# Will this change to a Trainium2 kernel pass its check?

The kernel runs 3 model parts in a row (gemma, jetmoe, whisper) on the 8 cores of one Trainium2 chip. It is written with Tile and Bass and kept as a source tree under src/, which a build step joins into one file. The check builds it, runs it in the instruction-level simulator with the race detector on, and compares the outputs with a reference. The source before the change passes.

## The change

~~~diff
--- a/src/gemma/order.py
+++ b/src/gemma/order.py
@@ -159,12 +159,13 @@
         if t == 2:
             send_residual(k, 3)
         if t == 3:
+            finish(k, 0)
             finish(k, 1)
             k.ex_out.release(k.x1)
         yield
         run(products[t], 1)
-        if t > 1:
-            finish(k, 2 * t - 4)
+        if t == 3:
+            finish(k, 2)
         run(products[t])
     yield
     share(k, 3, "z")
--- a/src/jetmoe/order.py
+++ b/src/jetmoe/order.py
@@ -50,7 +50,6 @@
         pick_mine(k)
         weigh_rows(k)
     else:
-        sum_squares(k, 0)
         overflow_flag(k)
         weigh_turn(k)
         load_slots_in_use(k)
@@ -60,11 +59,12 @@
     transpose_half(k, b, 1, "scalar")
     gather_tile(k, b)
 def last_tiles(k):
-    sum_squares(k, 1)
-    norm_scales(k, 0)
+    sum_squares(k, 0)
     gather_tile(k, 2)
     transpose_half(k, 2, 0, "vector")
     transpose_half(k, 2, 1, "scalar")
+    sum_squares(k, 1)
+    norm_scales(k, 0)
     gather_tile(k, 3)
     for b in (2, 3):
         sum_squares(k, b)
--- a/src/schedule.py
+++ b/src/schedule.py
@@ -31,7 +31,6 @@
             jetmoe.load_routed(j, 1)
         else:
             jetmoe.route(j, t)
-    gemma.store(g, 0)
     run(tail, 1)
     jetmoe.tile_ahead(j, 0, between=lambda: run(tail, 1))
     jetmoe.tile_ahead(j, 1)
@@ -40,7 +39,7 @@
     jetmoe.last_tiles(j)
     run(tail)
     jetmoe.connect(j)
-    for t in (1, 2, 3):
+    for t in range(4):
         gemma.store(g, t)
     jetmoe.load_shared_down(j)
     jetmoe.load_routed(j, 3)
~~~

## Review

The diff moves finish(k, ...) calls in src/gemma/order.py around line 159, sum_squares in src/jetmoe/order.py, and gemma.store(g, 0) in src/schedule.py. This look reads around the first hunk: which function holds the loop over t, what are products, and where do the yields fall?

~~~text
$ cat -n src/gemma/order.py | sed -n '105,184p'
105	    u = [gate_up(k, 0, t, t) for t in range(NT)]
106	    run(u[0], 1)
107	    share(k, 2, "x")
108	    mlp_input(k, 2)
109	    run(u[0], 1)
110	    residual(k, 3)
111	    play((u[0], 1), (s[0], 1))
112	    share(k, 3, "x")
113	    mlp_input(k, 3)
114	    play((u[1], 1), s[0], u[0], (u[1], 1), (s[1], 1), (u[1], 1), s[1], u[1], (u[2], 3), (s[2], 1))
115	    k.ex.settle()
116	    k.ex_hid = Exchange(k.net, [tile[:] for tile in k.hid.values()], sends=12, lanes=5, stream="hid")
117	    load_gate_up(k, 2, None)
118	    k.free("wo")
119	    load_down(k, [("wo", 8)])
120	    send_hidden(k, 0, 0, 0)
121	    send_hidden(k, 0, 1, 1)
122	    play((u[3], 1), s[2], u[2])
123	    send_hidden(k, 0, 2, 2)
124	    play((u[3], 1), (s[3], 1), (u[3], 1), s[3], u[3])
125	    send_hidden(k, 0, 3, 3)
126	    k.free("w0")
127	    load_down(k, [("w0", 21)])
128	def other_groups(k):
129	    for n in range(NT, NG * NT):
130	        g, t = divmod(n, NT)
131	        if n >= len(k.hid_mine):
132	            k.ex_hid.release(k.hid_mine[n % len(k.hid_mine)])
133	        gate_up_pipeline(k, g, t, n)
134	        send_hidden(k, g, t, n)
135	        if n == 7:
136	            k.free("w1")
137	            load_down(k, [("w1", 7)])
138	            yield
139	def output(k, first):
140	    k.free("w2", "wr")
141	    k.y_mine = [k.tile("w2", f"y_mine{t}", [P, COLS]) for t in range(NT)]
142	    k.y_all = [k.tile("w2", f"y{t}", [P, N_CORES, COLS], at=GEMMA_Y[0] - GEMMA["w2"][0] + t * 2 * D) for t in range(NT)]
143	    k.zg = [k.tile("wr", f"zg{t}", [P, COLS], F32) for t in range(2)]
144	    k.zg += [k.tile("wr", "zg2", [P, COLS], F32, at=0), k.tile("wr", "zg3", [P, COLS])]
145	    k.zg_all = k.tile("wr", "zg_all", [P, N_CORES, COLS])
146	    k.row["z"], k.rows["z"] = (k.tile("wr", n, [P, P], F32) for n in ("row_z", "rows_z"))
147	    k.ex_out = Exchange(k.net, [tile[:] for tile in (*k.y_all, k.rows["z"], k.zg_all)], sends=9, lanes=9, stream="out")
148	    products = [down(k, t) for t in range(NT)]
149	    run(products[0], 1)
150	    k.hidden_sent = next(products[0])
151	    yield
152	    run(products[0])
153	    for t in (1, 2, 3):
154	        run(products[t], 1)
155	        share(k, t - 1, "z")
156	        if t == 1:
157	            k.ex_hid.settle()
158	            k.ex.settle()
159	        if t == 2:
160	            send_residual(k, 3)
161	        if t == 3:
162	            finish(k, 1)
163	            k.ex_out.release(k.x1)
164	        yield
165	        run(products[t], 1)
166	        if t > 1:
167	            finish(k, 2 * t - 4)
168	        run(products[t])
169	    yield
170	    share(k, 3, "z")
171	    send_unscaled(k, 3)
172	    yield
173	    yield from finish_here(k, 3, first)
174	    k.ex_out.settle()
175	def handed(k):
176	    return Handed([tile[:].rearrange("p r c -> p (r c)") for tile in k.y_all])
~~~

Lines 139-174 show that finish(k, 0) used to run at t == 2 and now runs at t == 3; zg2 is placed at offset 0 of wr, where zg0 may lie. This look asks which lines define finish, down, share, finish_here and store, and which lines use zg, y_mine and ex_out.

~~~text
$ grep -rnE 'def (finish|finish_here|down|share|store|send_unscaled|send_residual|residual|output|connect|last_tiles|sum_squares|norm_scales|tile|free|route|tile_ahead)\(|\bzg\b|y_mine|ex_out|hidden_sent|zg_all' src
src/jetmoe/dispatch.py:6:def sum_squares(k, b):
src/jetmoe/dispatch.py:10:def norm_scales(k, u):
src/jetmoe/order.py:38:def route(k, step):
src/jetmoe/order.py:57:def tile_ahead(k, b, between=lambda: None):
src/jetmoe/order.py:62:def last_tiles(k):
src/jetmoe/order.py:74:def connect(k):
src/jetmoe/combine.py:35:def store(k, b):
src/whisper/mlp.py:77:def down(k, dn):
src/whisper/order.py:57:def connect(k, handed):
src/whisper/project.py:12:def residual(k, res, bias, gain, name, more=None):
src/schedule.py:26:    jetmoe.prefetch(j, after=g.hidden_sent)
src/gemma/norm.py:15:def share(k, t, n):
src/gemma/norm.py:16:    i, exchange = "yxz".index(n), k.ex_out if n == "z" else k.ex
src/gemma/mlp.py:51:def down(k, t):
src/gemma/mlp.py:55:    weigh(k, t, "z", y[:], k.g_m2[:], k.zg[t][:])
src/gemma/mlp.py:56:def finish(k, t):
src/gemma/mlp.py:57:    add_residual(k, t, "z", k.y_mine[t][:], k.zg[t][:], k.x1[:, t, :])
src/gemma/mlp.py:58:    k.ex_out.gather(k.y_all[t][:], k.y_mine[t][:])
src/gemma/mlp.py:59:def send_residual(k, t):
src/gemma/mlp.py:60:    k.ex_out.gather(k.y_all[t][:], k.x1[:, t, :])
src/gemma/mlp.py:61:def send_unscaled(k, t):
src/gemma/mlp.py:62:    k.ex_out.gather(k.zg_all[:], k.zg[t][:])
src/gemma/mlp.py:63:def finish_here(k, t, first):
src/gemma/mlp.py:64:    y, zg = (tile[:].rearrange("p r c -> p (r c)") for tile in (k.y_all[t], k.zg_all))
src/gemma/mlp.py:68:            out=y[:, cols], in0=zg[:, cols], scalar=r, in1=y[:, cols], op0=ALU.mult, op1=ALU.add
src/gemma/mlp.py:71:def store(k, t):
src/gemma/order.py:139:def output(k, first):
src/gemma/order.py:141:    k.y_mine = [k.tile("w2", f"y_mine{t}", [P, COLS]) for t in range(NT)]
src/gemma/order.py:143:    k.zg = [k.tile("wr", f"zg{t}", [P, COLS], F32) for t in range(2)]
src/gemma/order.py:144:    k.zg += [k.tile("wr", "zg2", [P, COLS], F32, at=0), k.tile("wr", "zg3", [P, COLS])]
src/gemma/order.py:145:    k.zg_all = k.tile("wr", "zg_all", [P, N_CORES, COLS])
src/gemma/order.py:147:    k.ex_out = Exchange(k.net, [tile[:] for tile in (*k.y_all, k.rows["z"], k.zg_all)], sends=9, lanes=9, stream="out")
src/gemma/order.py:150:    k.hidden_sent = next(products[0])
src/gemma/order.py:163:            k.ex_out.release(k.x1)
src/gemma/order.py:174:    k.ex_out.settle()
src/gemma/oproj.py:12:def residual(k, t):
src/common/arena.py:32:    def tile(self, region, name, shape, dtype=BF16, at=None):
src/common/arena.py:47:    def free(self, *regions):
src/common/stream.py:86:    def store(self, pieces, queue=None):
~~~

The grep puts down at src/gemma/mlp.py:51, its weigh of zg[t] at line 55, finish at 56-58 and store at 71. This look asks at which yields of down the weigh of zg[2] stands relative to finish(k, 0), and what finish, send_residual, finish_here and store read and send.

~~~text
$ cat -n src/gemma/mlp.py | sed -n '24,80p'
24	def gate_up_pipeline(k, g, t, n):
25	    nc, names = k.nc, ("w_gate", "w_up")
26	    ps = {name: k.bank(name + "_piped", [P, 3, P], turn=n) for name in names}
27	    gate, gelu, up, h = k.gate, k.gelu[n % 2], k.up[n % 2], k.hid_mine[n % len(k.hid_mine)]
28	    pe, dve, act = range(3)
29	    read = [*(k.w_all[name, g] for name in names), *k.w_rest.values(), k.h_main[t], k.h_rest[t]]
30	    r2 = k.r2[:, t : t + 1, :].to_broadcast([P, 3, P])
31	    with k.sections.counted(f"gate_up{n}", "step", 3) as s:
32	        multiplied = []
33	        for name in names:
34	            for j in range(3):
35	                last = accumulate(nc, ps[name][:, j, :], operands(k, name, g, t, j))
36	            multiplied.append(s.mark(last, pe, read if multiplied else ()))
37	        s.wait(nc.vector, multiplied[0])
38	        scaled_gate = nc.vector.tensor_tensor(out=gate[:], in0=ps["w_gate"][:], in1=r2, op=ALU.mult)
39	        s.wait(nc.scalar, s.mark(scaled_gate, dve, [ps["w_gate"]]))
40	        activation = nc.scalar.activation(out=gelu[:], in_=gate[:], func=ACTF.Gelu_apprx_tanh)
41	        activated = s.mark(activation, act, [gate])
42	        s.wait(nc.vector, multiplied[1])
43	        scaled_up = nc.vector.tensor_tensor(out=up[:], in0=ps["w_up"][:], in1=r2, op=ALU.mult)
44	        s.wait(nc.vector, activated, s.mark(scaled_up, dve, [ps["w_up"], k.r2]))
45	        hidden = nc.vector.tensor_tensor(out=h[:], in0=gelu[:], in1=up[:], op=ALU.mult)
46	        s.mark(hidden, dve, [gelu, up, h])
47	def send_hidden(k, g, t, n):
48	    k.ex_hid.gather(k.hid[t, g][:], k.hid_mine[n % len(k.hid_mine)][:])
49	ORDER = [(r, g, j) for some in (range(6), (6, 7)) for g in range(NG) for r in some for j in range(3)]
50	SHARE_BEHIND, FINISH_BEHIND = 8, 60
51	def down(k, t):
52	    y = k.bank("y2", [P, COLS], turn=t)
53	    pairs = [(k.hid[t, g][:, r, j, :], k.w_down[9 * r + 3 * g + j]) for r, g, j in ORDER]
54	    yield from accumulate_in_parts(k.nc, y[:], pairs, (SHARE_BEHIND, FINISH_BEHIND))
55	    weigh(k, t, "z", y[:], k.g_m2[:], k.zg[t][:])
56	def finish(k, t):
57	    add_residual(k, t, "z", k.y_mine[t][:], k.zg[t][:], k.x1[:, t, :])
58	    k.ex_out.gather(k.y_all[t][:], k.y_mine[t][:])
59	def send_residual(k, t):
60	    k.ex_out.gather(k.y_all[t][:], k.x1[:, t, :])
61	def send_unscaled(k, t):
62	    k.ex_out.gather(k.zg_all[:], k.zg[t][:])
63	def finish_here(k, t, first):
64	    y, zg = (tile[:].rearrange("p r c -> p (r c)") for tile in (k.y_all[t], k.zg_all))
65	    r = scale(k, t, "z")
66	    for cols in (slice(0, first), slice(first, D)):
67	        k.last_finished = k.nc.vector.scalar_tensor_tensor(
68	            out=y[:, cols], in0=zg[:, cols], scalar=r, in1=y[:, cols], op0=ALU.mult, op1=ALU.add
69	        )
70	        yield
71	def store(k, t):
72	    for _, rank in k.net.peers.arms([SP]):
73	        if not rank:
74	            k.stream.store([(k.out[ts(t, P), :], k.y_all[t][:].rearrange("p r c -> p (r c)"))])
~~~

The grep also gave tile at src/common/arena.py:32 and free at line 47. This look asks where tile places a tile with at=0 against one without at, and whether overlapping tiles of a region get any dependency from the arena itself.

~~~text
$ cat -n src/common/arena.py | sed -n '1,70p'
1	from src.common.base import BF16, BYTES, F32, product
2	SBUF_BYTES = 212992
3	N_BANKS = 8
4	BANK_BYTES = 2048
5	def rounded(n, to=32):
6	    return (n + to - 1) // to * to
7	def overlap(a, b):
8	    return a[0] < b[0] + b[1] and b[0] < a[0] + a[1]
9	def check_apart(one, other):
10	    shared = [(a, b) for a in one for b in other if overlap(a, b)]
11	    assert not shared, shared
12	class Arena:
13	    def __init__(self, sbuf, psum):
14	        self.sbuf, self.psum, self.count = sbuf, psum, 0
15	    def place(self, name, shape, dtype, at):
16	        size = product(shape[1:]) * BYTES[dtype]
17	        assert 0 <= at and at + size <= SBUF_BYTES and at % 32 == 0, (name, at, size)
18	        return self.sbuf.tile(list(shape), dtype, name=name, offset=at)
19	    def bank(self, name, shape, dtype, bank):
20	        size = product(shape[1:]) * BYTES[dtype]
21	        assert bank * BANK_BYTES + size <= N_BANKS * BANK_BYTES, (name, bank, size)
22	        self.count += 1
23	        return self.psum.tile(list(shape), dtype, name=f"{name}_{self.count}", offset=bank * BANK_BYTES)
24	class Space:
25	    def __init__(self, arena, layer, regions, banks):
26	        self.arena, self.layer, self.regions, self.banks = arena, layer, regions, banks
27	        ranges = sorted(regions.values())
28	        for n, one in enumerate(ranges):
29	            check_apart([one], ranges[n + 1 :])
30	        assert sum(ranges[-1]) <= SBUF_BYTES, (layer, ranges[-1])
31	        self.used = dict.fromkeys(regions, 0)
32	    def tile(self, region, name, shape, dtype=BF16, at=None):
33	        first, size = self.regions[region]
34	        need = rounded(product(shape[1:]) * BYTES[dtype])
35	        if at is None:
36	            at = self.used[region]
37	            self.used[region] += need
38	        assert at + need <= size, (self.layer, region, name, at, need, size)
39	        return self.arena.place(f"{self.layer}_{name}", shape, dtype, first + at)
40	    def lay(self, owner, region, dtype=BF16, **shapes):
41	        for name, shape in shapes.items():
42	            if isinstance(shape, tuple):
43	                tiles = [self.tile(region, f"{name}{i}", shape[1], dtype) for i in range(shape[0])]
44	            else:
45	                tiles = self.tile(region, name, shape, dtype)
46	            setattr(owner, name, tiles)
47	    def free(self, *regions):
48	        for region in regions:
49	            self.used[region] = 0
50	    def bank(self, role, shape, dtype=F32, turn=0):
51	        banks = role if isinstance(role, int) else self.banks[role]
52	        if not isinstance(banks, int):
53	            banks = banks[turn % len(banks)]
54	        return self.arena.bank(f"{self.layer}_{role}", shape, dtype, banks)
~~~

Lines 143-144 with arena lines 35-39 put zg0 and zg2 both at offset 0 of wr, and mlp lines 51-57 show zg[2] written at the end of products[2], now before finish(k, 0) reads zg[0]. This look asks where the Tile library handles tiles placed with offset= that overlap.

~~~text
$ grep -rnE '[Oo]verlap.*(tile|slot|offset)|(tile|slot)s?.*overlap|[Dd]eadlock|stale|offset: int \| None|released_by|use.after|clobber' lib/concourse
(library or docs, not printed)
~~~

The matches name tile_scheduler.py lines 119-185 for a deadlock over parked instructions and slot waits. This look asks where the documentation states what an earlier tile and a later tile on overlapping offsets owe each other.

~~~text
$ grep -rnE 'offset=|[Oo]verlap.*tile|tile.*overlap|[Dd]eadlock|releas.*(tile|slot)|(tile|slot).*releas' docs
(library or docs, not printed)
~~~

The grep answers that docs/trainium-docs/programming-models/02-tile.md line 48 makes the first write of a tile wait for the last use of tiles that were written before it on those bytes, with limits at lines 61-65 and a deadlock case at line 62. This look asks whether the wait covers users of the earlier tile that are issued after the new write, and whether that makes a cycle.

~~~text
$ cat -n docs/trainium-docs/programming-models/02-tile.md | sed -n '46,90p'
(library or docs, not printed)
~~~

Line 48 states that a first write waits for the last use of earlier-written tiles on its bytes, and line 206 from the earlier grep says of a manual schedule that the build ends in a deadlock where an instruction needs a pool slot which nothing but a later instruction of its own engine frees. The definition of share points to src/gemma/norm.py. Which engines issue weigh's write of zg and add_residual's read of zg?

~~~text
$ cat -n src/gemma/norm.py | sed -n '1,60p'
1	from src.common.base import ALU, F32, P
2	from src.common.matmul import spread_row
3	from src.common.norms import rsqrt_of_shares, share_column, square_sum
4	from src.gemma.config import COLS, EPS, ROOT_D
5	def make_gain(k, name, raw, shape):
6	    gain = k.tile("keep", name, shape, F32)
7	    k.nc.vector.tensor_scalar_add(gain[:], raw, 1.0)
8	    return gain
9	def make_row_gain(k, name, i):
10	    ps = k.bank("gain", [P, COLS], turn=i)
11	    spread_row(k.nc, ps[:], k.g2_raw[:, i, :], k.const)
12	    return make_gain(k, name, ps[:], [P, COLS])
13	def own_squares(k, values, total):
14	    square_sum(k.nc, k.junk[:, 0 : values.shape[1]], values, total, scale=ROOT_D)
15	def share(k, t, n):
16	    i, exchange = "yxz".index(n), k.ex_out if n == "z" else k.ex
17	    rows = k.rows[n][32 * t : 32 * t + 8, :]
18	    row = k.row[n][32 * t : 32 * t + 1, :]
19	    k.last_row = share_column(k, exchange, k.shares[t][:, i : i + 1], row, rows, f"row_{n}", turn=t)
20	def scale(k, t, n):
21	    eight, i = slice(32 * t, 32 * t + 8), "yxz".index(n)
22	    r = k.r[t][:, 2 * i : 2 * i + 2]
23	    return rsqrt_of_shares(k, k.rows[n][eight, :], k.const.ones32[eight, 0:1], r, EPS, f"sum_{n}", turn=t)
24	def weigh(k, t, n, y, gain, out):
25	    i = "yxz".index(n)
26	    own_squares(k, y, k.shares[t][:, i : i + 1])
27	    k.nc.vector.tensor_tensor(out=out, in0=y, in1=gain, op=ALU.mult)
28	def add_residual(k, t, n, out, y, x):
29	    k.nc.vector.scalar_tensor_tensor(out=out, in0=y, scalar=scale(k, t, n), in1=x, op0=ALU.mult, op1=ALU.add)
~~~

Documentation line 206 ties the stop to the written order of a manual schedule. This look asks whether the kernel sets a manual schedule, where, and where weigh, add_residual and the sums of src/jetmoe are used or defined.

~~~text
$ grep -rnE 'manual_schedule|TileContext|reuse_waits|def (weigh|add_residual|scale|accumulate_in_parts|run|play)\(|sum_squares\(|norm_scales\(|squares|"wr"' src
src/jetmoe/dispatch.py:6:def sum_squares(k, b):
src/jetmoe/dispatch.py:10:def norm_scales(k, u):
src/jetmoe/order.py:11:    evacuate_gathered, gather_tile, norm_scales, slot_scales, slot_scales_prepare, sum_squares, transpose_half,
src/jetmoe/order.py:53:        sum_squares(k, 0)
src/jetmoe/order.py:63:    sum_squares(k, 1)
src/jetmoe/order.py:64:    norm_scales(k, 0)
src/jetmoe/order.py:70:        sum_squares(k, b)
src/jetmoe/order.py:73:    norm_scales(k, 1)
src/jetmoe/routed.py:12:    def run(self, order, before=()):
src/schedule.py:6:    with program.tc.manual_schedule():
src/gemma/norm.py:13:def own_squares(k, values, total):
src/gemma/norm.py:20:def scale(k, t, n):
src/gemma/norm.py:24:def weigh(k, t, n, y, gain, out):
src/gemma/norm.py:26:    own_squares(k, y, k.shares[t][:, i : i + 1])
src/gemma/norm.py:28:def add_residual(k, t, n, out, y, x):
src/gemma/order.py:140:    k.free("w2", "wr")
src/gemma/order.py:143:    k.zg = [k.tile("wr", f"zg{t}", [P, COLS], F32) for t in range(2)]
src/gemma/order.py:144:    k.zg += [k.tile("wr", "zg2", [P, COLS], F32, at=0), k.tile("wr", "zg3", [P, COLS])]
src/gemma/order.py:145:    k.zg_all = k.tile("wr", "zg_all", [P, N_CORES, COLS])
src/gemma/order.py:146:    k.row["z"], k.rows["z"] = (k.tile("wr", n, [P, P], F32) for n in ("row_z", "rows_z"))
src/gemma/plan.py:25:    k.w_rest = {name: k.tile("wr", f"{name}_rest", [P, 2, FC]) for name in ("w_gate", "w_up")}
src/gemma/oproj.py:6:from src.gemma.norm import add_residual, own_squares, scale, weigh
src/gemma/oproj.py:14:    own_squares(k, k.x1[:, t, :], k.shares[t][:, 1:2])
src/common/plan.py:10:    "wr": (101376, 9216),
src/common/steps.py:1:def run(steps, count=None):
src/common/steps.py:9:def play(*steps):
src/common/steps.py:21:    def run(self, names, load=1):
src/common/matmul.py:10:def accumulate_in_parts(nc, out, pairs, cuts):
~~~

Norm lines 27 and 29 show the write of zg and the read of zg both on nc.vector, and src/schedule.py line 6 opens manual_schedule. The grep gave run and accumulate_in_parts by file; this look asks how many yields accumulate_in_parts has, hence whether weigh of zg[2] is issued before t == 3.

~~~text
$ cat -n src/common/matmul.py | sed -n '1,30p'
1	from src.common.base import BF16, P
2	from src.common.evacuate import copy
3	def accumulate(nc, out, pairs, start=True, stop=True, raises=None, **how):
4	    pairs = list(pairs)
5	    for n, (lhsT, rhs) in enumerate(pairs):
6	        last = nc.tensor.matmul(out, lhsT, rhs, start=start and n == 0, stop=stop and n == len(pairs) - 1, **how)
7	        if raises is not None:
8	            raises[0].signal(last, *(raises[1] if n == len(pairs) - 1 else ()))
9	    return last
10	def accumulate_in_parts(nc, out, pairs, cuts):
11	    pairs, last = list(pairs), None
12	    for n, (lhsT, rhs) in enumerate(pairs):
13	        if n in cuts:
14	            yield last
15	        last = nc.tensor.matmul(out, lhsT, rhs, start=n == 0, stop=n == len(pairs) - 1)
16	def multiply_used(nc, out, lhsT, rhs, register, whole, **how):
17	    if not whole:
18	        out, rhs = out.shape_from_register(register), rhs.shape_from_register(register)
19	    return nc.tensor.matmul(out, lhsT, rhs, skip_group_check=True, **how)
20	def turn(nc, outs, blocks, ident, raises=None):
21	    for n, (out, block) in enumerate(zip(outs, blocks)):
22	        rows = block.shape[0]
23	        last = nc.tensor.transpose(out, block, ident[0:rows, 0:rows])
24	        if raises is not None:
25	            raises[0].signal(last, *(raises[1] if n == len(outs) - 1 else ()))
26	    return last
27	def multiply_out(k, engine, out, role, pairs, turns=0):
28	    ps = k.bank(role, list(out.shape), turn=turns)
29	    last = accumulate(k.nc, ps[:], pairs)
30	    copy(k.nc, engine, out, ps[:])
~~~

This look on src/common/steps.py, which the grep named, asks what run(products[t]) without a count and run(products[t], 1) advance, so that the position of weigh against finish(k, 0) is settled for t == 2.

~~~text
$ cat -n src/common/steps.py | sed -n '1,22p'
1	def run(steps, count=None):
2	    while count is None or count > 0:
3	        try:
4	            next(steps)
5	        except StopIteration:
6	            return
7	        if count is not None:
8	            count -= 1
9	def play(*steps):
10	    for step in steps:
11	        if callable(step):
12	            step()
13	        elif isinstance(step, tuple):
14	            run(*step)
15	        else:
16	            run(step)
17	class Background:
18	    def __init__(self, k, units, conflicts):
19	        self.k, self.units, self.conflicts = k, units, conflicts
20	        self.copy_out, self.pending, self.loads = None, "", []
21	    def run(self, names, load=1):
22	        for name in names.split():
~~~

The diff also moves gemma.store(g, 0) later and moves jetmoe sums past gather_tile and transpose_half. This look at src/schedule.py asks in which order output, jetmoe steps and the stores are issued under manual_schedule at line 6.

~~~text
$ cat -n src/schedule.py | sed -n '1,60p'
1	from src.common.steps import run
2	from src.gemma import order as gemma
3	from src.jetmoe import order as jetmoe
4	from src.whisper import order as whisper
5	def run_layers(program):
6	    with program.tc.manual_schedule():
7	        g, j, w = gemma.Gemma(program), jetmoe.Jetmoe(program), whisper.Whisper(program)
8	        gemma.attention(g)
9	        gemma.first_group(g)
10	        gemma_to_jetmoe(g, j)
11	        jetmoe.before_routed(j)
12	        jetmoe.routed(j)
13	        jetmoe_to_whisper(j, w)
14	        whisper.self_attention(w)
15	        whisper.self_output(w)
16	        whisper.cross_attention(w)
17	        whisper.cross_mixing(w)
18	        whisper.cross_output(w, stores=lambda: jetmoe.collected(j))
19	def gemma_to_jetmoe(g, j):
20	    mlp, tail = gemma.other_groups(g), gemma.output(g, first=jetmoe.D)
21	    run(mlp, 1)
22	    jetmoe.begin(j)
23	    run(mlp)
24	    jetmoe.route(j, 0)
25	    run(tail, 1)
26	    jetmoe.prefetch(j, after=g.hidden_sent)
27	    jetmoe.receive(j, gemma.handed(g))
28	    for t in range(3):
29	        run(tail, 1)
30	        if t == 0:
31	            jetmoe.load_routed(j, 1)
32	        else:
33	            jetmoe.route(j, t)
34	    gemma.store(g, 0)
35	    run(tail, 1)
36	    jetmoe.tile_ahead(j, 0, between=lambda: run(tail, 1))
37	    jetmoe.tile_ahead(j, 1)
38	    run(tail, 1)
39	    jetmoe.load_routed(j, 2, after=g.last_finished)
40	    jetmoe.last_tiles(j)
41	    run(tail)
42	    jetmoe.connect(j)
43	    for t in (1, 2, 3):
44	        gemma.store(g, t)
45	    jetmoe.load_shared_down(j)
46	    jetmoe.load_routed(j, 3)
47	def jetmoe_to_whisper(j, w):
48	    head, tail = whisper.prepare(w), jetmoe.combine(j)
49	    run(head, 1)
50	    run(tail, 1)
51	    head.send(j.rows_sent)
52	    run(tail)
53	    run(head)
54	    jetmoe.fallback(j)
55	    whisper.connect(w, jetmoe.handed(j))
56	    jetmoe.open_root(j)
57	    w.drips += jetmoe.collections(j)
~~~

Lines 50 and 54 of src/gemma/mlp.py hand accumulate_in_parts two cuts, and run without a count exhausts products[2] inside iteration t == 2, so weigh of zg2 precedes finish(k, 0) on nc.vector. The schedule lines give the order of calls but not whether route or later gathers read y_all[0] or write near the delayed store; that and the delayed jetmoe sums stay open. What does the check report for the zg0 and zg2 order?

## Verdict

1. The change delays finish(k, 0) from t == 2 to t == 3, moves jetmoe sum_squares and norm_scales, and delays gemma.store(g, 0).
2. src/gemma/order.py line 140 frees wr. Line 143 then puts zg0 at offset 0 (arena lines 35-37), and line 144 puts zg2 there with at=0. Both have shape [P, COLS] in F32, so they share every byte.
3. The read of zg0 is scalar_tensor_tensor in norm line 29, on nc.vector. The write of zg2 is tensor_tensor in norm line 27, on nc.vector, at mlp line 55. Two cuts give down two yields, so run(products[2]) at order line 168 issues that write in iteration t == 2.
4. Before: finish(k, 0) stood ahead of line 168 at t == 2, so zg0's last use preceded zg2's write.
5. Now: zg2's write precedes finish(k, 0). Tile makes the first write of a tile wait for the last use of tiles that were written before it on those bytes, and for zg2 that use is the later nc.vector instruction. src/schedule.py line 6 opens manual_schedule, so each engine keeps its written order. The write waits on an instruction behind it: a cycle, which the build likely reports as a deadlock.
6. Open: readers of y_all[0] in jetmoe.route, the bytes used by the moved jetmoe sums, and what the delayed store meets at its new place were not settled. The build would likely stop at step 5 before a run could show them.

Forecast: deadlock.

## The check

~~~text
tile_stack_gemma_jetmoe_whisper.py: 50 modules, 3099 lines
E   concourse.bass_interp.DeadlockException: Deadlock detected!
E   Tile jetmoe_ring9_2903 (needed by I-13156, InstRemoteWaitInc from src/common/sections.py:27) is waiting for a slot of tag 'offset=73728 bytes=8192 bufs=1 align_bytes=32' of pool 'sbuf' (bufs=1); live tiles on the bytes of that tag's free slots: gemma_hid30_1676, gemma_hid31_1677.
E   Tile gemma_zg2_3539 (needed by I-3870, InstTensorTensor from src/gemma/norm.py:27) is waiting for a slot of tag 'offset=101376 bytes=1152 bufs=1 align_bytes=32' of pool 'sbuf' (bufs=1); all of that tag's slots are held by gemma_zg0_3537.
E   Tile gemma_sum_z_113_3892 (needed by I-3893, InstMatmult from src/common/norms.py:31) is waiting for a slot of tag 'offset=14336 bytes=2048 bufs=1 align_bytes=32' of pool 'psum' (bufs=1); all of that tag's slots are held by gemma_sum_z_112_3885.
E   If the tiles on a line above must be live at the same time, raise bufs= for their tag or give some of them another tag.
E   If tiles on the same bytes must be live at the same time, give one of them other bytes, for example with offset= or a larger ring window.
Core 0 deadlocked waiting for tile slot jetmoe_ring9_2903 (space=SB, bytes=1048576, tag=Some("offset=73728 bytes=8192 bufs=1 align_bytes=32_sbuf_95")) in I-13156
Core 0 deadlocked waiting for tile slot gemma_zg2_3539 (space=SB, bytes=147456, tag=Some("offset=101376 bytes=1152 bufs=1 align_bytes=32_sbuf_95")) in I-3870
Core 0 deadlocked waiting for tile slot gemma_sum_z_113_3892 (space=PSUM, bytes=262144, tag=Some("offset=14336 bytes=2048 bufs=1 align_bytes=32_psum_98")) in I-3893
(cores stuck: [0]; every core's waits and its program are in check.log)
1 failed
~~~

## Finding the cause

The check reports that gemma_zg2, needed by I-3870 at src/gemma/norm.py line 27, waits for the bytes held by gemma_zg0; the zg0 cycle is confirmed, while the ring9 and sum_z waits are not yet explained. Which regions, sizes and tiles of the gemma layout could give zg2 bytes of its own?

~~~text
$ grep -rnE 'GEMMA|COLS|"w2"|"keep"|"hid"|"sum_z"|sum_\{n\}|NT\b.*=|^ +"[a-z0-9]+": \([0-9]+, [0-9]+\)' src
src/jetmoe/dispatch.py:12:        k.mean_square, k.rstd = (k.tile("keep", n, [P, TB], F32) for n in ("mean_square", "rstd"))
src/jetmoe/dispatch.py:38:    hi = k.tile("keep", "rs_hi", [P, TB])
src/jetmoe/dispatch.py:39:    lo = k.tile("keep", "rs_lo", [P, TB])
src/jetmoe/dispatch.py:47:    k.slot_rstd = k.tile("keep", "slot_rstd", [P, CAP], F32)
src/jetmoe/owners.py:26:    k.starts = k.tile("keep", "starts", [1, E + 1], I32)
src/jetmoe/owners.py:41:    k.mask_own = k.tile("keep", "mask_own", [OWN, E])
src/jetmoe/owners.py:44:    k.own_pos = k.tile("keep", "own_pos", [OWN, 2, E], F32)
src/jetmoe/owners.py:49:    ext = k.tile("keep", "ext", [OWN, E], F32)
src/jetmoe/owners.py:51:    loc = k.tile("keep", "loc", [OWN, E], F32)
src/jetmoe/owners.py:53:    r1 = k.tile("keep", "r1", [OWN, E], F32)
src/jetmoe/owners.py:55:    weight = k.tile("keep", "weight", [OWN, E], F32)
src/jetmoe/owners.py:57:    k.q = k.tile("keep", "q", [OWN, 2, E, 16])
src/jetmoe/owners.py:65:    k.weigh = k.tile("keep", "weigh", [P, 2, OWN])
src/jetmoe/fallback.py:14:    k.groups = k.tile("keep", "groups", [P, n])
src/jetmoe/fallback.py:17:    k.limit = k.tile("keep", "limit", [n, 1], F32)
src/jetmoe/fallback.py:22:    over = k.tile("keep", "over", [n, E + 1], F32)
src/jetmoe/fallback.py:25:    k.over = k.tile("keep", "over16", [n, 1])
src/jetmoe/fallback.py:31:    k.flag = k.tile("keep", "flag", [1, 1], I32)
src/jetmoe/fallback.py:40:        self.hid = tile("hid", "hid", [P, NF, P])
src/jetmoe/fallback.py:41:        self.hT = tile("hid", "hT", [P, ND, P])
src/jetmoe/fallback.py:42:        self.gates = tile("hid", "gates", [P, E])
src/jetmoe/fallback.py:43:        self.mine = tile("hid", "mine", [P, E], F32)
src/jetmoe/fallback.py:46:            setattr(self, n, tile("hid", n, [P, 1], F32))
src/jetmoe/plan.py:22:    lay("keep", sx=[P, D])
src/jetmoe/plan.py:23:    lay("keep", F32, sg_s=[P, FSL], sg_last=[P, FSL])
src/jetmoe/plan.py:24:    lay("keep", hs=(2, [P, FSL]), s_send=[P, TB, DSL], wsd=[P, FSJ, DSL])
src/jetmoe/plan.py:25:    k.junk = k.tile("keep", "junk", [P, D], at=KEEP_JUNK)
src/whisper/mlp.py:29:    k.hid = k.tile("work", "hid", [P, NM, T])
src/gemma/norm.py:4:from src.gemma.config import COLS, EPS, ROOT_D
src/gemma/norm.py:6:    gain = k.tile("keep", name, shape, F32)
src/gemma/norm.py:10:    ps = k.bank("gain", [P, COLS], turn=i)
src/gemma/norm.py:12:    return make_gain(k, name, ps[:], [P, COLS])
src/gemma/norm.py:23:    return rsqrt_of_shares(k, k.rows[n][eight, :], k.const.ones32[eight, 0:1], r, EPS, f"sum_{n}", turn=t)
src/gemma/config.py:3:NT = 4
src/gemma/config.py:7:COLS = D // N_CORES
src/gemma/mlp.py:3:from src.gemma.config import COLS, D, KD, NG
src/gemma/mlp.py:52:    y = k.bank("y2", [P, COLS], turn=t)
src/gemma/order.py:6:from src.common.plan import GEMMA, GEMMA_BANKS, GEMMA_Y
src/gemma/order.py:10:from src.gemma.config import COLS, D, KD, NG, NT
src/gemma/order.py:23:        super().__init__(program, "gemma", Space(program.arena, "gemma", GEMMA, GEMMA_BANKS))
(110 lines in all)
~~~

The grep for "wr" listed src/common/plan.py line 10 as the region (101376, 9216). This look reads the region table there: where do wr, w2 and keep lie, and where is y placed in them?

~~~text
$ cat -n src/common/plan.py | sed -n '1,60p'
1	from src.common.arena import check_apart
2	CONST = (210688, 2304)
3	GEMMA = {
4	    "h2": (0, 18432),
5	    "hid0": (18432, 18432),
6	    "hid1": (36864, 18432),
7	    "hid2": (55296, 18432),
8	    "hid3": (73728, 18432),
9	    "wo": (92160, 9216),
10	    "wr": (101376, 9216),
11	    "w0": (110592, 24576),
12	    "w1": (135168, 24576),
13	    "w2": (159744, 24576),
14	    "keep": (184320, 26368),
15	}
16	GEMMA_Y = (162176, 18432)
17	JETMOE = {
18	    "ring": (0, 90112),
19	    "hs_all": (90112, 11264),
20	    "mine2": (105472, 1024),
21	    "mine0": (159744, 1536),
22	    "xT": (110592, 16384),
23	    "recv": (126976, 8192),
24	    "rows": (135168, 8064),
25	    "ws": (143232, 11264),
26	    "early": (154496, 5248),
27	    "x": (162176, 18432),
28	    "late": (180608, 3712),
29	    "keep": (184320, 23808),
30	    "next": (208128, 2560),
31	}
32	DENSE = {"w": (110592, 24576), "hid": (143232, 11264), "x": (188416, 19712)}
33	WHISPER = {
34	    "remote": (0, 32768),
35	    "first": (32768, 57344),
36	    "memT": (90112, 15360),
37	    "late": (106496, 28672),
38	    "early": (135168, 8064),
39	    "wide": (143232, 15744),
40	    "work": (180608, 27520),
41	    "x": (208128, 2560),
42	}
43	GEMMA_BANKS = {
44	    "xT": (0, 1, 6), "rot": 7, "k": 2, "v": 3, "q": (4, 5),
45	    "scores": 6, "turned": 1, "mix": 7,
46	    "gain": (7, 2), "y": (2, 3), "row_y": 1, "row_x": 1, "sum_y": 0, "sum_x": 6, "x1T": 0, "r2": 6,
47	    "w_gate": (4, 2), "w_up": (5, 3),
48	    "w_gate_piped": (0, 2, 4), "w_up_piped": (1, 3, 5),
49	    "y2": (6, 5), "row_z": (0, 0, 0, 1), "sum_z": (7, 7, 7, 0),
50	}
51	DOWN_BANKS = ((0, 3), (3, 3), (6, 3), (9, 3), (12, 2), (14, 2))
52	CUT_BANKS = ({"vector": 0, "scalar": 1}, {"vector": 2, "scalar": 3}, {"vector": 4}, {"scalar": 5})
53	TURN_BANKS = ((6, 7), (6, 7), (0, 1), (4, 5))
54	SUM_BANKS = ({"vector": 2, "scalar": 3}, {"vector": 6, "scalar": 7}, {"vector": 6}, {"scalar": 7})
55	WHISPER_BANKS = {
56	    "b_qkv": 2, "columns": 5,
57	    "x_own": 3, "hT": (7, 5), "qk": 6, "v": 7, "qk_turned": 5, "qkc_turned": 7,
58	    "self_scores": (6, 5, 7), "self_P": 6, "self_mix": 5,
59	    "project": (5, 6), "gram": 7,
60	    "memT": (0, 1),
~~~

The grep for "wr" also listed src/gemma/plan.py line 25. This look reads the gemma plan: which tiles fill each region, and does any region have bytes left for a tile of 1152 bytes at the time of output?

~~~text
$ cat -n src/gemma/plan.py | sed -n '1,70p'
1	from functools import partial
2	from src.common.base import F32, N_CORES, P, ts
3	from src.gemma.config import COLS, D, FC, HD, KD, NT, T
4	def place_tiles(k):
5	    lay = partial(k.space.lay, k)
6	    lay("hid0", x=(NT, [P, D]))
7	    lay("hid1", xT=(2, [P, KD, 256]))
8	    lay("hid2", wq=[P, KD, HD], wk=[P, KD, P], wv=[P, KD, P])
9	    lay("hid3", mixT=(NT, [P, N_CORES, 2, P]))
10	    lay("wo", wo=[P, 16, COLS])
11	    lay("h2", h_main=(NT, [P, 16, P]), h_rest=(NT, [P, 2, P]))
12	    lay("w1", rot_raw=[P, 2, NT, P], g2_raw=[1, 2, COLS], cs=[P, 3, T], rot=[P, 2, NT, P])
13	    lay("w1", k_raw=(2, [P, 2, 256]), kT=(2, [P, 2, 256]), v=(2, [P, 2, 2, P]))
14	    lay("w1", tmp_k=(2, [P, 2, 256]), tmp_q=(2, [P, 2, P]), q_raw=(2, [P, 2, P]))
15	    lay("w2", k_mine=(2, [P, 256]), v_mine=(2, [P, 2, P]), qT=(NT, [P, 2, P]), mix=(NT, [P, 2, P]))
16	    lay("w2", F32, tanh=(2, [P, 384]), yg=(NT, [P, COLS]))
17	    lay("w2", p=(2, [P, 384]), pT=(2, [P, 384]), junk_x=[P, D])
18	    lay("keep", ga_raw=[P, KD], xs=[P, NT, COLS], gm_raw=[P, 2], gr_raw=[16, 2], junk=[P, COLS], x1=[P, NT, COLS])
19	    lay("keep", F32, sx=[P, NT], sx_eps=[P, NT], ra=[P, NT], r2=[P, NT, P], diag=[P, P], gate=[P, 3, P])
20	    lay("keep", F32, st=(2, [P, 8]), shares=(NT, [P, 8]), r=(NT, [P, 8]))
21	    lay("keep", x1T=(NT, [P, 2, P]), x1rT=(NT, [16, 2, P]), gelu=(2, [P, 3, P]), up=(2, [P, 3, P]))
22	    lay("keep", hid_mine=(5, [P, 3, P]))
23	    k.row = {n: k.tile("keep", f"row_{n}", [P, P], F32) for n in "yx"}
24	    k.rows = {n: k.tile("keep", f"rows_{n}", [P, P], F32) for n in "yx"}
25	    k.w_rest = {name: k.tile("wr", f"{name}_rest", [P, 2, FC]) for name in ("w_gate", "w_up")}
26	    for name in ("w_gate", "w_up"):
27	        gate_up_columns(k, name, 0)
28	def gate_up_columns(k, name, g):
29	    w = k.w_all[name, g] = k.tile(f"w{g}", f"{name}{g}", [P, 16, 384])
30	    k.w_main[name, g] = [w[:, :, ts(j, P)] for j in range(3)]
31	    return w
~~~

The diff moved sums in src/jetmoe/order.py, and what route reads was left open. This look asks what route, tile_ahead and last_tiles issue between the finish steps.

~~~text
$ cat -n src/jetmoe/order.py | sed -n '20,90p'
20	from src.jetmoe.plan import place_tiles
21	from src.jetmoe.route import make_constants, pick_mine, route_counts, route_positions, routing_products
22	from src.jetmoe.routed import gate_section, up_section, up_start_section
23	from src.jetmoe.shared import shared_activate, shared_gather_send, shared_products, shared_rows_exchange, shared_turn
24	class Jetmoe(Layer):
25	    def __init__(self, program):
26	        super().__init__(program, "jetmoe", Space(program.arena, "jetmoe", JETMOE, {}))
27	def begin(k):
28	    place_tiles(k)
29	    load_small(k)
30	    load_shared(k)
31	    make_constants(k)
32	def prefetch(k, after):
33	    load_routed(k, 0, after)
34	    k.nc.scalar.preload_act_table(ACTF.Silu)
35	    make_zeros(k, "late")
36	def receive(k, handed):
37	    k.x = handed.columns(D)
38	def route(k, step):
39	    if step == 0:
40	        route_counts(k)
41	        owned_mask(k)
42	        owner_totals(k)
43	        overflow_limits(k)
44	    elif step == 1:
45	        routing_products(k)
46	        route_positions(k)
47	        window_starts(k)
48	        overflow_counts(k)
49	        owned_positions(k)
50	        pick_mine(k)
51	        weigh_rows(k)
52	    else:
53	        overflow_flag(k)
54	        weigh_turn(k)
55	        load_slots_in_use(k)
56	def tile_ahead(k, b, between=lambda: None):
57	    transpose_half(k, b, 0, "vector")
58	    between()
59	    transpose_half(k, b, 1, "scalar")
60	    gather_tile(k, b)
61	def last_tiles(k):
62	    sum_squares(k, 0)
63	    gather_tile(k, 2)
64	    transpose_half(k, 2, 0, "vector")
65	    transpose_half(k, 2, 1, "scalar")
66	    sum_squares(k, 1)
67	    norm_scales(k, 0)
68	    gather_tile(k, 3)
69	    for b in (2, 3):
70	        sum_squares(k, b)
71	    for h in range(2):
72	        transpose_half(k, 3, h, "vector")
73	    norm_scales(k, 1)
74	def connect(k):
75	    remote = [k.hs_all[:], k.sx[0:OWN, :], k.x_next[:], *(tile[:] for tile in k.y_recv)]
76	    k.ex = Exchange(k.net, remote, sends=3 + len(BATCHES) + 2, lanes=len(BATCHES) + 1)
77	def before_routed(k):
78	    shared_products(k, 0)
79	    hs = [shared_activate(k, 0)]
80	    shared_products(k, 1)
81	    slot_scales_prepare(k)
82	    slot_scales(k)
83	    hs.append(shared_activate(k, 1))
84	    evacuate_gathered(k, (ND - 1,))
85	    shared_products(k, 2)
86	    shared_turn(k, 0, hs[0])
87	    evacuate_gathered(k, range(0, 4))
88	    shared_turn(k, 1, hs[1])
89	    hs.append(shared_activate(k, 2))
90	    evacuate_gathered(k, range(4, BLOCKS_BEFORE))
~~~

The plan gives wr 9216 bytes. There zg3 and zg2 can change places, since zg3 is written after t == 3's finish(k, 0). The jetmoe steps call dispatch. Which tiles do sum_squares, norm_scales and gather_tile use?

~~~text
$ cat -n src/jetmoe/dispatch.py | sed -n '1,60p'
1	from src.common.base import ALU, BF16, F32, P, ts
2	from src.common.evacuate import copy, scaled_blocks, split_in_two
3	from src.common.matmul import accumulate, turn
4	from src.common.norms import rsqrt_by_power, square_sum
5	from src.jetmoe.config import CAP, D, EPS, ND, PER_BANK, STRIDE, TB
6	def sum_squares(k, b):
7	    if b == 0:
8	        k.ssq = k.tile("early", "ssq", [P, TB], F32)
9	    square_sum(k.nc, k.junk[:], k.x[b][:], k.ssq[:, b : b + 1])
10	def norm_scales(k, u):
11	    if u == 0:
12	        k.mean_square, k.rstd = (k.tile("keep", n, [P, TB], F32) for n in ("mean_square", "rstd"))
13	    two = ts(u, TB // 2)
14	    k.nc.gpsimd.tensor_scalar(k.mean_square[:, two], k.ssq[:, two], 1.0 / D, EPS, ALU.mult, ALU.add)
15	    rsqrt_by_power(k.nc, k.rstd[:, two], k.mean_square[:, two], k.const)
16	def x_blocks(k, b):
17	    return k.x[b][:].rearrange("p (q j) -> p j q", j=ND)
18	def transpose_half(k, b, h, engine):
19	    js, place = ts(h, ND // 2), k.bank((0, 7)[h], [P, ND // 2, P], BF16)
20	    blocks = x_blocks(k, b)[:, js, :]
21	    k.last_turned = turn(
22	        k.nc, [place[:, j, :] for j in range(ND // 2)], [blocks[:, j, :] for j in range(ND // 2)], k.const.ident
23	    )
24	    scaled_blocks(k.nc, engine, k.xT[:, js, ts(b, P)], place[:], k.gT[:, js])
25	def gather_place(k, j):
26	    bank = k.ps[1 + j // PER_BANK]
27	    o = (j % PER_BANK) * STRIDE
28	    return bank[:, o : o + CAP]
29	def gather_tile(k, b):
30	    nc = k.nc
31	    for j in range(ND):
32	        nc.tensor.matmul(
33	            gather_place(k, j), x_blocks(k, b)[:, j, :], k.pick[:, b, :],
34	            start=b == 0 and j % PER_BANK == 0, stop=b == TB - 1, skip_group_check=True,
35	        )
36	def slot_scales_prepare(k):
37	    nc = k.nc
38	    hi = k.tile("keep", "rs_hi", [P, TB])
39	    lo = k.tile("keep", "rs_lo", [P, TB])
40	    split_in_two(nc, hi[:], lo[:], k.rstd[:])
41	    k.rs_wide = k.tile("late", "rs_wide", [P, 2, TB, P])
42	    for n, part in enumerate((hi, lo)):
43	        nc.vector.tensor_copy(k.rs_wide[:, n], part[:].rearrange("p (b o) -> p b o", o=1).to_broadcast([P, TB, P]))
44	def slot_scales(k):
45	    nc, out = k.nc, k.ps[6][:, 2 * STRIDE : 2 * STRIDE + CAP]
46	    accumulate(nc, out, [(k.rs_wide[:, n // TB, n % TB, :], k.pick[:, n % TB, :]) for n in range(2 * TB)])
47	    k.slot_rstd = k.tile("keep", "slot_rstd", [P, CAP], F32)
48	    copy(nc, "vector", k.slot_rstd[:], out)
49	def evacuate_gathered(k, js, signal=None):
50	    nc = k.nc
51	    for j in js:
52	        done = nc.vector.scalar_tensor_tensor(
53	            k.hT[:, j, :], gather_place(k, j), k.gT[:, j : j + 1], k.slot_rstd[:], ALU.mult, ALU.mult
54	        )
55	        if signal is not None:
56	            done.then_inc(signal, 1)
~~~

Lines 147 and 163 of src/gemma/order.py use Exchange with sends=9 and lanes=9 and release(k.x1). Where are Exchange, its gather, settle and release defined?

~~~text
$ grep -rnE 'class Exchange|def (gather|settle|release|share_column|rsqrt_of_shares|store|square_sum)\(|lanes' src/common
src/common/stream.py:86:    def store(self, pieces, queue=None):
src/common/steps.py:29:    def settle(self):
src/common/exchange.py:14:class Exchange:
src/common/exchange.py:15:    def __init__(self, net, buffers, sends, lanes, stream=None, tally=False):
src/common/exchange.py:17:        self.block = net.block(buffers, sends + lanes, stream)
src/common/exchange.py:19:        slots = list(self.cc.sems)[-(sends + lanes) :]
src/common/exchange.py:20:        self.arrivals, self.lanes, self.tally = slots[:sends], slots[sends:], tally
src/common/exchange.py:27:        lane = self.lanes.pop(0)
src/common/exchange.py:28:        self.lanes.append(lane)
src/common/exchange.py:53:    def gather(self, dst, src):
src/common/exchange.py:107:    def release(self, tile):
src/common/exchange.py:110:    def settle(self):
src/common/norms.py:4:def square_sum(nc, junk, values, total, scale=1.0):
src/common/norms.py:23:def share_column(k, exchange, column, row, rows, bank, turn=0):
src/common/norms.py:29:def rsqrt_of_shares(k, rows, ones, scratch, eps, bank, turn=0):
~~~

The grep gave lines 27-28 of src/common/exchange.py, where lanes pop and append in turn, gather at 53, release at 107. This look asks whether an arrival or lane is tied to the order of issue, and so whether share(2) ahead of finish(k, 0) matters.

~~~text
$ cat -n src/common/exchange.py | sed -n '14,93p'
14	class Exchange:
15	    def __init__(self, net, buffers, sends, lanes, stream=None, tally=False):
16	        self.tc, self.nc, self.peers = net.tc, net.nc, net.peers
17	        self.block = net.block(buffers, sends + lanes, stream)
18	        self.cc = self.block.__enter__()
19	        slots = list(self.cc.sems)[-(sends + lanes) :]
20	        self.arrivals, self.lanes, self.tally = slots[:sends], slots[sends:], tally
21	        self.unread = []
22	        self.to_root = []
23	        self.at_root = []
24	    def _lane(self, wanted=True):
25	        if not wanted:
26	            return None
27	        lane = self.lanes.pop(0)
28	        self.lanes.append(lane)
29	        while not self.tally and any(u[0] is lane for u in self.unread):
30	            self._settle_oldest()
31	        return lane
32	    def _close(self):
33	        if self.block is not None:
34	            self.block.__exit__(None, None, None)
35	            self.block = None
36	    def _sent(self, lane, count, sources):
37	        self._close()
38	        if lane is not None:
39	            self.unread.append((lane, count, sources))
40	    @property
41	    def last_send(self):
42	        return self.cc.last_trigger
43	    def everyone(self, dst, src, announce=True, lane=True, **pattern):
44	        arrived, lane = self.arrivals.pop(0), self._lane(lane)
45	        how = {} if lane is None else {"local_sem": lane}
46	        inc = self.cc.remote_dma_broadcast_einops(dst, src, remote_sem=arrived, **how, **pattern)
47	        self._sent(lane, self.nc.gpsimd.remote_dma_broadcast_local_sem_inc, [src])
48	        if announce:
49	            self.announce((arrived, inc, [dst]))
50	        return arrived, inc, [dst]
51	    def scatter(self, dst, src, pattern, **how):
52	        return self.everyone(dst, src, rearrange=pattern, **how)
53	    def gather(self, dst, src):
54	        free = " ".join("abcd"[: len(src.shape) - 1])
55	        return self.everyone(dst, src, repeat=f"R p {free} -> S p R {free}")
56	    def announce(self, arrival):
57	        sem, inc, buffers = arrival
58	        self.cc.wait_inc(sem, inc, acquire=buffers)
59	    def _transfer(self, to, mask, pieces, arrived):
60	        pieces = [([src], [bass.Dst(dst, rid=to.rid, pnc=to.pnc, write_sem=arrived.sem)]) for dst, src in pieces]
61	        return bass.RemoteDMATransfer(dma_engine_mask=mask, pieces=pieces, alu_op=bass.HOSTGEN_ALU_COPY)
62	    def pair(self, moves):
63	        arrived, lane = self.arrivals.pop(0), self._lane()
64	        share = EVERY_ENGINE // len(moves(0))
65	        for arm, rank in self.peers.arms():
66	            transfers = []
67	            for n, (flip, pieces) in enumerate(moves(rank % 2)):
68	                to, mask = self.peers.reach(arm, rank ^ flip)
69	                mine = sum(1 << e for e in range(n * share, (n + 1) * share))
70	                assert mask & mine == mine, (arm.logical, mask)
71	                transfers.append(self._transfer(to, mine, pieces, arrived))
72	            self.cc.remote_dma_fused(transfers, local_sem=lane)
73	        every = [piece for parity in range(2) for _, pieces in moves(parity) for piece in pieces]
74	        self._sent(lane, EVERY_ENGINE, [src for _, src in every])
75	        self.announce((arrived, EVERY_ENGINE, [dst for dst, _ in every]))
76	    def root(self, pieces, buffers, lane=True, own=False, wait=True):
77	        arrived, lane = self.arrivals.pop(0), self._lane(lane)
78	        if lane is not None:
79	            self.to_root.append((lane, [src for _, src in pieces(0)]))
80	        for arm, rank in self.peers.arms():
81	            to, mask = self.peers.reach(arm, 0)
82	            if rank or own:
83	                how = {} if lane is None else {"local_sem": lane}
84	                self.cc.remote_dma_fused([self._transfer(to, mask, pieces(rank), arrived)], **how)
85	            if not rank and wait:
86	                self._wait_at_root(arrived, own, mask, buffers)
87	        self._close()
88	        if not wait:
89	            self.at_root.append((arrived, own))
90	    def _wait_at_root(self, arrived, own, mask, buffers):
91	        increments = self.peers.root_increments + own * mask.bit_count()
92	        self.cc.wait_inc(arrived, increments, acquire=list(buffers))
93	    def root_arrived(self, buffers):
~~~

Dispatch line 8 allocates ssq in the region early when sum_squares(k, 0) is called, now after route(k, 2) and load_routed(j, 2). Which other tiles are placed in early or freed there?

~~~text
$ grep -rnE 'early|free\(|"late"|k\.ssq|last_finished|junk' src/jetmoe
src/jetmoe/dispatch.py:8:        k.ssq = k.tile("early", "ssq", [P, TB], F32)
src/jetmoe/dispatch.py:9:    square_sum(k.nc, k.junk[:], k.x[b][:], k.ssq[:, b : b + 1])
src/jetmoe/dispatch.py:14:    k.nc.gpsimd.tensor_scalar(k.mean_square[:, two], k.ssq[:, two], 1.0 / D, EPS, ALU.mult, ALU.add)
src/jetmoe/dispatch.py:41:    k.rs_wide = k.tile("late", "rs_wide", [P, 2, TB, P])
src/jetmoe/owners.py:9:        half = k.tile("early", f"{name}_{n}", [prod.shape[0], rows, n // 2], F32)
src/jetmoe/owners.py:15:    both = k.tile("early", "both", [P, 2, E], F32)
src/jetmoe/owners.py:18:    sums = k.tile("early", "sums", [P, 2], F32)
src/jetmoe/owners.py:20:    k.mine_total = k.tile("early", "mine_total", [P, 1])
src/jetmoe/owners.py:22:    k.own_before = k.tile("early", "own_before", [P, OWN])
src/jetmoe/fallback.py:37:        self.x, self.h, self.junk = (tile("x", n, [P, D]) for n in ("x", "h", "junk"))
src/jetmoe/fallback.py:58:    square_sum(nc, s.junk[:], s.x[:], s.ssq[:])
src/jetmoe/route.py:9:    k.space.lay(k, "early", lower=[P, P], before=[P, E + 1], pair=[P, OWN])
src/jetmoe/route.py:16:    index = k.tile("early", "index", [P, CAP], I32)
src/jetmoe/route.py:18:    k.iota1 = k.tile("early", "iota1", [P, CAP], F32)
src/jetmoe/route.py:20:    k.space.lay(k, "early", F32, peak=[P, 2 * E - 1], is_mine=[P, E])
src/jetmoe/route.py:26:    k.routed_to = k.tile("early", "mask", [P, TB, E], F32)
src/jetmoe/route.py:28:    run = k.earlier = k.tile("early", "run", [P, TB, E], F32)
src/jetmoe/route.py:33:    k.total = k.tile("early", "total", [P, E])
src/jetmoe/route.py:35:    k.gT = k.tile("early", "gT", [P, ND], F32)
src/jetmoe/route.py:50:    pos = k.tile("early", "pos", [P, TB, E], F32)
src/jetmoe/route.py:54:    k.pos1 = k.tile("early", "pos1", [P, TB, E], F32)
src/jetmoe/route.py:59:    prod = k.tile("early", "prod", [P, TB, E], F32)
src/jetmoe/route.py:61:    mine = k.tile("early", "mine", [P, TB], F32)
src/jetmoe/route.py:63:    k.pick = k.tile("early", "pick", [P, TB, CAP])
src/jetmoe/order.py:35:    make_zeros(k, "late")
src/jetmoe/plan.py:15:    k.free("xT", "ws")
src/jetmoe/plan.py:17:    k.free("x")
src/jetmoe/plan.py:25:    k.junk = k.tile("keep", "junk", [P, D], at=KEEP_JUNK)
src/jetmoe/plan.py:26:    lay("early", gates=[P, TB, E])
src/jetmoe/loads.py:16:    k.space.lay(k, "early", gT16=[P, ND], gates_own=[OWN, E])
~~~

The grep placed the stream's store at src/common/stream.py line 86, which gemma.store calls for y_all. This look asks what queue it uses.

~~~text
$ cat -n src/common/stream.py | sed -n '30,100p'
30	            if flight is not None and len(self.sent) >= flight:
31	                queue.wait_ge(*self.sent[-flight])
32	            at = ts(part, shape[0] // dmas)
33	            queue.dma_start(out=dst[:, at], in_=src[:, at]).then_inc(self.fed[i % n], 16)
34	            self.count[i % n] += 16
35	            self.sent.append((self.fed[i % n], self.count[i % n]))
36	        self.landed.append(self.sent[-1])
37	    def take(self, engine, i):
38	        engine.wait_ge(*self.landed[i])
39	        return self.slots[i % len(self.slots)]
40	    def next(self, n):
41	        return self.holding(self.issued, self.issued + n - 1)
42	    def holding(self, first, last):
43	        return [self.slots[i % len(self.slots)] for i in range(first, min(last + 1, first + len(self.slots)))]
44	class Reader:
45	    def __init__(self, ring, engine, signals, first, pieces, per_piece):
46	        self.ring, self.engine, self.signals, self.first = ring, engine, signals, first
47	        self.per_piece, self.left, self.taken = per_piece, [per_piece] * pieces, 0
48	    def block(self, n):
49	        piece, at = divmod(n, self.per_piece)
50	        while self.taken <= piece:
51	            self.ring.take(self.engine, self.first + self.taken)
52	            self.taken += 1
53	        slots = self.ring.slots
54	        return slots[(self.first + piece) % len(slots)][:, ts(at, P)]
55	    def used(self, n, instruction, *sems):
56	        piece = n // self.per_piece
57	        self.left[piece] -= 1
58	        self.signals.signal(instruction, *sems, *([] if self.left[piece] else [self.ring.freed]))
59	class Stream:
60	    def __init__(self, tc, sections):
61	        self.tc, self.nc, self.sections, self.turn = tc, tc.nc, sections, 0
62	    def load(self, name, loads, after=None, flight=SLOTS, **how):
63	        sync, landed = self.nc.sync, []
64	        with self.sections.counted(name, "load", SLOTS) as section:
65	            if after is not None:
66	                start_after(self.tc, section.marker, after)
67	            fed = [(ring, pieces) for ring, pieces in loads if isinstance(ring, Ring)]
68	            slots = fed and fed[0][0].next(sum(len(pieces) for _, pieces in fed))
69	            if slots:
70	                section.mark(sync.nop(), self._turn(), slots)
71	            for tiles, pieces in loads:
72	                for piece in pieces:
73	                    if isinstance(tiles, Ring):
74	                        tiles.issue(sync, *piece, **how)
75	                        continue
76	                    if len(landed) >= flight:
77	                        section.wait(sync, landed[-flight])
78	                    load = sync.dma_start(out=piece[0], in_=piece[1])
79	                    landed.append(section.mark(load, self._turn(), tiles, by=16))
80	    def _turn(self):
81	        n, self.turn = self.turn, (self.turn + 1) % SLOTS
82	        return n
83	    def aside(self, queue, pieces):
84	        for dst, src in pieces:
85	            queue.dma_start(out=dst, in_=src)
86	    def store(self, pieces, queue=None):
87	        for dst, src in pieces:
88	            (queue or self.nc.sync).dma_start(out=dst, in_=src)
89	    def behind(self, instruction, pieces):
90	        for n, (dst, src) in enumerate(pieces):
91	            load = self.nc.sync.dma_start(out=dst, in_=src)
92	            if n == 0:
93	                start_after(self.tc, load.ins, instruction)
94	    def one_by_one(self, pieces):
95	        return [lambda instruction, piece=piece: self.behind(instruction, [piece]) for piece in pieces]
~~~

Exchange lines 27-31 give each of the nine sends its own lane of nine, so share(k, 2) before finish(k, 0) settles none; the grep shows ssq among the early tiles and the store uses nc.sync behind load_routed. Exchange.release's body at line 107 was not in those lines and stays unread. Does the check pass when zg2 has own bytes and zg3 takes those of zg0?

The message names gemma_zg2, needed by the tensor_tensor at src/gemma/norm.py line 27, waiting for offset 101376, 1152 bytes, held by gemma_zg0. Lines 143-144 of src/gemma/order.py place both there. The change moved finish(k, 0), the last reader of zg0 through norm.py line 29, from t == 2 to t == 3, behind the write of zg2 that line 169 issues at t == 2. Both are on nc.vector under manual_schedule, so the write waits for an instruction behind it. The waits for ring9 and sum_z_113 likely follow from the stopped vector engine. The write of zg3 comes after the moved finish(k, 0), so zg3 can take zg0's bytes and zg2 its own. In wr: 3 * 1152 for zg0 to zg2, 8 * 576 for zg_all, 2 * 512 for row_z and rows_z, 9088 of 9216.

~~~diff
--- a/src/gemma/order.py
+++ b/src/gemma/order.py
@@ -140,8 +140,8 @@
     k.free("w2", "wr")
     k.y_mine = [k.tile("w2", f"y_mine{t}", [P, COLS]) for t in range(NT)]
     k.y_all = [k.tile("w2", f"y{t}", [P, N_CORES, COLS], at=GEMMA_Y[0] - GEMMA["w2"][0] + t * 2 * D) for t in range(NT)]
-    k.zg = [k.tile("wr", f"zg{t}", [P, COLS], F32) for t in range(2)]
-    k.zg += [k.tile("wr", "zg2", [P, COLS], F32, at=0), k.tile("wr", "zg3", [P, COLS])]
+    k.zg = [k.tile("wr", f"zg{t}", [P, COLS], F32) for t in range(3)]
+    k.zg.append(k.tile("wr", "zg3", [P, COLS], at=0))
     k.zg_all = k.tile("wr", "zg_all", [P, N_CORES, COLS])
     k.row["z"], k.rows["z"] = (k.tile("wr", n, [P, P], F32) for n in ("row_z", "rows_z"))
     k.ex_out = Exchange(k.net, [tile[:] for tile in (*k.y_all, k.rows["z"], k.zg_all)], sends=9, lanes=9, stream="out")
~~~

The build likely accepts the order, since the write of zg3 over zg0 at t == 3 comes after finish(k, 0) and zg2 has bytes of its own. The run then likely passes with outputs matching the reference; the body of release was not read.

~~~text
tile_stack_gemma_jetmoe_whisper.py: 50 modules, 3099 lines
Relative error of output 0 in the simulator: 7.891e-03
Relative error of output 1 in the simulator: 8.938e-03
Relative error of output 2 in the simulator: 1.002e-02
1 passed
~~~

## Why

In src/gemma/order.py, lines 143-144 placed zg0 and zg2 on the same bytes of region wr. The change moved finish(k, 0), which reads zg0 on nc.vector (src/gemma/norm.py line 29), behind the write of zg2 on nc.vector (line 27), inside the manual_schedule of src/schedule.py line 6. So that write waited for a read written after it on its own engine, and the build stopped: gemma_zg2, needed by I-3870, waited for the slot held by gemma_zg0. The patch kept the new order, gave zg2 bytes of its own and put zg3 at zg0's offset, and the check passed. No run isolates how the waits for ring9 and sum_z_113 arose.

In the source before the change and in the version that passed, zg0's read stood ahead of the write of the tile sharing its offset; in the failing version it stood behind, on the same engine.

Read before the verdict: src/gemma/order.py:105-184, src/gemma/mlp.py:24-80, src/common/arena.py:1-70, docs/trainium-docs/programming-models/02-tile.md:46-90, src/gemma/norm.py:1-60, src/common/matmul.py:1-30, src/common/steps.py:1-22, src/schedule.py:1-60.
